# Will this change to a Trainium2 kernel pass its check?

The kernel runs 3 model parts in a row (siglip, confl, internlm) on the 8 cores of one Trainium2 chip. It is written with Tile and Bass and kept as a source tree under src/, which a build step joins into one file. The check builds it, runs it in the instruction-level simulator with the race detector on, and compares the outputs with a reference. The source before the change passes.

## The change

~~~diff
--- a/src/common/exchange.py
+++ b/src/common/exchange.py
@@ -58,6 +58,12 @@
     def grant_pieces(self, recv):
         for i, piece in enumerate(recv):
             self.grant(f"recv{i}", piece)
+    def mark(self):
+        sem = self._sem()
+        signal = self.cc.remote_sem_update_broadcast(sem, release=[])
+        inc = signal.ins.remote_sem_inc()
+        for _ in range(8):
+            self.cc.wait_inc(sem, inc // 8, block_collective=True)
     def claim(self, name):
         if name in self.credits:
             self.cc.wait_inc(*self.credits.pop(name), block_collective=True)
--- a/src/confl/ffn.py
+++ b/src/confl/ffn.py
@@ -14,6 +14,7 @@
     nc, s = e.nc, e.cf
     norm.center(e, x, xm, K, W, 1, s.h, s.sq[:, :, 0:W], [1, 2], {"x": src, "sq": s.sq}, AF.Silu, 5)
     arrived = e.X.centred(s.hall, s.rall, s.h, e.c.rs[:, 0:W])
+    e.X.mark()
     nc.gpsimd.tensor_scalar(s.xb[:], norm.spread(vec(s, f"b_{n}down"), W), 0.5, None, op0=OP.mult)
     nc.gpsimd.tensor_tensor(s.xb[:], s.xb[:], x, OP.add)
     return arrived
@@ -27,6 +28,7 @@
     s, b = e.cf, COL2["b_f1up"]
     f.up(e, s.hall, s.rall, K, s.f1up, FF, s.cols2[:, b : b + 4], AF.Silu, s.hid, [s.cols2])
     f.down(e, s.hid, FF, s.f1down, s.send, s.recv)
+    e.X.mark()
 def norm_second(e):
     s = e.cf
     arrived = normed(e, "f2", s.xf[:], s.xm, [s.xf, s.xm])
--- a/src/main.py
+++ b/src/main.py
@@ -10,7 +10,7 @@
 from src.siglip.config import SHARDS as SG_SHARDS
 from src.siglip.plan import ARRIVALS as SG_ARRIVALS, PLAN as SG_PLAN
 ALL = ("core_a", "core_b", "hbm")
-TRANSFERS = 40
+TRANSFERS = 47
 class Env:
     def __init__(self, tc, ins, outs):
         self.tc, self.nc, self.ins, self.outs = tc, tc.nc, ins, outs
--- a/src/schedule.py
+++ b/src/schedule.py
@@ -61,6 +61,7 @@
     cache.load_keys(e, range(9, 12))
     cf_qkv.qkv(e)
     arrived = cf_attn.attention(e)
+    e.X.mark()
     cf_proj.window(e)
     conv.bias(e)
     sg_ffn.turned(e)
--- a/src/siglip/attn.py
+++ b/src/siglip/attn.py
@@ -48,4 +48,5 @@
     }
     attn.attention(e, q, k, s.v, s.P, s.PT, s.top[:, 0:8], s.top[:, 8:16], send, DH, 0, windows, fill, tensors, (3, 7))
     e.X.scatter(s.mixr[:], s.mixs[:])
+    e.X.mark()
 
--- a/src/siglip/ffn.py
+++ b/src/siglip/ffn.py
@@ -37,6 +37,7 @@
 def down(e):
     s = e.sg
     f.down(e, s.hid, FF, s.wdown, s.send, s.recv)
+    e.X.mark()
 def total(e):
     s = e.sg
     def seed(ps, m0, size):
--- a/src/siglip/proj.py
+++ b/src/siglip/proj.py
@@ -13,5 +13,6 @@
     proj.project(e, K, W, [s.wo], s.xb, s.x1, s.xm, [0, 1, 2, 3, 4], used, recv=recv, bias=column(s, "b_v"), src=s.mixT)
     norm.center(e, s.x1, s.xm, K, W, 0, s.h, s.sq, [6, 7], {"x": [s.x1, s.xm], "sq": s.sq}, AF.Gelu_apprx_tanh, 5)
     e.X.centred(s.hall, s.rall, s.h, e.c.rs[:, 0:W])()
+    e.X.mark()
     nc.gpsimd.tensor_tensor(s.xb[:], s.x1[:], norm.spread(column(s, "b_down"), W), OP.add)
 
~~~

## Review

The change adds a mark method to src/common/exchange.py that broadcasts a semaphore update with an empty release list and waits on it eight times, and six places call it. How does exchange.py create semaphores, and how do its existing grant, claim and scatter methods use signals and waits?

~~~text
$ cat -n src/common/exchange.py | sed -n '1,80p'
1	from concourse import mybir
2	from concourse.replica_groups import get_cc_xor_peer_info
3	class Exchange:
4	    def __init__(self, tc, cc):
5	        self.tc, self.cc, self.used, self.credits = tc, cc, 0, {}
6	    def _sem(self):
7	        self.used += 1
8	        return self.cc.sems[self.used - 1]
9	    def gather(self, every, mine, hold=False):
10	        self.sent(every, mine)(hold)
11	    def sent(self, every, mine):
12	        sem = self._sem()
13	        inc = self.cc.remote_dma_broadcast_einops(every, mine, remote_sem=sem, repeat="R p f -> S p R f")
14	        return lambda hold=False: self.cc.wait_inc(sem, inc, acquire=[every], block_collective=hold)
15	    def scatter(self, recv, send):
16	        self.scattered(recv, send)()
17	    def scattered(self, recv, send):
18	        sem = self._sem()
19	        inc = self.cc.remote_dma_broadcast_einops(
20	            recv.rearrange("p r f -> p (r f)"), send.rearrange("p s f -> p (s f)"), remote_sem=sem, rearrange="R p (S f) -> S p (R f)", sizes={"S": 8}
21	        )
22	        return lambda hold=False: self.cc.wait_inc(sem, inc, acquire=[recv], block_collective=hold)
23	    def to_first(self, *parts):
24	        sems = [self._sem() for _ in parts]
25	        for arm in self.tc.SwitchCoreId([mybir.EngineType.Pool], n=128):
26	            r = arm.logical % 8
27	            for sem, (every, mine) in zip(sems, parts):
28	                to = {s: get_cc_xor_peer_info(arm.logical - r + s, s, node_id_4=arm.node_id_4) for s in every}
29	                if r in to:
30	                    self.cc.remote_dma(
31	                        every[r], mine, remote_sem=sem, pid=to[r].peer_pid, routing_id=to[r].peer_routing_id, dma_engine_mask=to[r].peer_dma_mask
32	                    )
33	                if r == 0:
34	                    self.cc.wait_inc(sem, sum(t.peer_dma_mask.bit_count() for t in to.values()), acquire=list(every.values()))
35	    def neighbours(self, recv, send):
36	        sem = self._sem()
37	        for arm in self.tc.SwitchCoreId([mybir.EngineType.Pool], n=128):
38	            r, came = arm.logical % 8, 0
39	            for side, peer in enumerate((r - 1, r + 1)):
40	                if peer in range(8):
41	                    to, back = (get_cc_xor_peer_info(arm.logical - r + s, r ^ peer, node_id_4=arm.node_id_4) for s in (r, peer))
42	                    self.cc.remote_dma(
43	                        recv[:, 1 - side, :], send[:, side, :], remote_sem=sem, pid=to.peer_pid, routing_id=to.peer_routing_id, dma_engine_mask=to.peer_dma_mask
44	                    )
45	                    came += back.peer_dma_mask.bit_count()
46	                else:
47	                    self.tc.nc.gpsimd.memset(recv[:, side, :], 0.0)
48	            self.cc.wait_inc(sem, came, acquire=[recv])
49	    def on_first(self, queue, body):
50	        engines = {"sync": [mybir.EngineType.SP], "scalar": [mybir.EngineType.Activation, mybir.EngineType.SP]}[queue]
51	        for arm in self.tc.SwitchCoreId(engines, n=128):
52	            if arm.logical % 8 == 0:
53	                body()
54	    def grant(self, name, *buffers):
55	        sem = self._sem()
56	        signal = self.cc.remote_sem_update_broadcast(sem, release=[b[:] for b in buffers])
57	        self.credits[name] = (sem, signal.ins.remote_sem_inc())
58	    def grant_pieces(self, recv):
59	        for i, piece in enumerate(recv):
60	            self.grant(f"recv{i}", piece)
61	    def claim(self, name):
62	        if name in self.credits:
63	            self.cc.wait_inc(*self.credits.pop(name), block_collective=True)
64	    def centred(self, halls, rall, h, rs):
65	        self.claim("hall")
66	        for every, mine in zip(halls, h):
67	            self.gather(every[:], mine[:].rearrange("p k t -> p (k t)"))
68	        return self.sent(rall[:], rs)
~~~

exchange.py gives each transfer the next entry of cc.sems, and grant records the increment that remote_sem_inc returns while claim waits for it once. The hazards so far are partial waits of inc // 8 that may be met by any core's increments, and the count of semaphores. Where are remote_sem_update_broadcast, remote_sem_inc, wait_inc and block_collective defined in the library?

~~~text
$ grep -rnE 'def remote_sem_update_broadcast|def remote_sem_inc|def wait_inc|block_collective|class RemoteSem|remote_sem_inc\b' lib/concourse
(library or docs, not printed)
~~~

The grep placed wait_inc at line 727 of lib/concourse/tile.py, remote_sem_update_broadcast at line 1256 there, and an open-sends message at line 656 of lib/concourse/open_sends.py. Does wait_inc accept partial counts, how does it order successive waits on one semaphore, and what does block_collective execute?

~~~text
$ cat -n lib/concourse/tile.py | sed -n '727,806p'
(library or docs, not printed)
~~~

The grep placed remote_sem_update_broadcast at line 1256 of lib/concourse/tile.py. What does it do with an empty release list, what does it put on the queue, and does it count against a limit of sends still open?

~~~text
$ cat -n lib/concourse/tile.py | sed -n '1256,1330p'
(library or docs, not printed)
~~~

tile.py showed that block_collective makes the marker a Pool wait holding later sends of the collective. Open are the slot supply, the partial counts and the ordering of waits. Where in src/ are TRANSFERS, mark's neighbours and the collective itself used, and how many times are normed, down and the other touched functions called?

~~~text
$ grep -rnE 'TRANSFERS|tc\.collective|Exchange\(|normed\(|e\.X\.|norm_first|norm_second|ffn\.(first|down|up)|cf_ffn|sg_ffn|sg_attn|sg_proj' src
src/main.py:13:TRANSFERS = 40
src/main.py:35:        with tc.collective(replica_groups=[list(range(8))], shared_outs=e.arrivals(), sems=TRANSFERS) as cc:
src/main.py:36:            e.X = Exchange(tc, cc)
src/main.py:38:            assert e.X.used == TRANSFERS, e.X.used
src/schedule.py:3:from src.confl import attn as cf_attn, conv, ffn as cf_ffn, last, load as cf_load, out as cf_out, proj as cf_proj, qkv as cf_qkv
src/schedule.py:5:from src.siglip import attn as sg_attn, ffn as sg_ffn, load as sg_load, proj as sg_proj, qkv as sg_qkv
src/schedule.py:15:    sg_ffn.bias(e)
src/schedule.py:17:    sg_attn.attention(e)
src/schedule.py:18:    sg_ffn.prepare(e)
src/schedule.py:19:    sg_proj.residual_in(e)
src/schedule.py:26:    sg_proj.project(e)
src/schedule.py:27:    sg_ffn.left(e)
src/schedule.py:34:    sg_ffn.up(e)
src/schedule.py:35:    sg_ffn.down(e)
src/schedule.py:38:    cf_ffn.prepare(e, "f1", e.cf.f1up, 5)
src/schedule.py:40:    sg_ffn.total(e)
src/schedule.py:42:    cf_ffn.norm_first(e)
src/schedule.py:49:    cf_ffn.first(e)
src/schedule.py:52:    cf_ffn.total(e)
src/schedule.py:53:    cf_qkv.normed(e)
src/schedule.py:66:    sg_ffn.turned(e)
src/schedule.py:70:    sg_ffn.send(e)
src/schedule.py:73:    sg_ffn.store_own(e)
src/schedule.py:81:    arrived = cf_ffn.norm_second(e)
src/schedule.py:86:    cf_ffn.residuals(e)
src/schedule.py:88:    sg_ffn.store(e)
src/internlm/attn.py:92:    e.X.gather(s.mall[:], s.mixT[:])
src/internlm/out.py:16:    e.X.on_first("scalar", lambda: e.nc.scalar.dma_start(out=e.outs[1][384:512, :], in_=e.il.rowsz[:]))
src/internlm/out.py:28:    e.X.to_first(proj.gathered(e.y[1], e.cf.yn[:]), ({r: s.yall[:, r, :] for r in range(1, 8)}, s.yall[:, 0, :]))
src/internlm/out.py:30:    e.X.on_first("sync", lambda: e.nc.sync.dma_start(out=e.outs[2][:, :], in_=e.il.yall[:].rearrange("p r f -> p (r f)")))
src/common/proj.py:73:    e.X.on_first(queue, body)
src/common/proj.py:76:    e.X.on_first(queue, lambda: getattr(e.nc, queue).dma_start(out=out[64:n, :], in_=y[64:n, :]))
src/common/ffn.py:29:    e.X.grant("hall", *halls, rs)
src/common/ffn.py:63:        e.X.claim(f"recv{i}")
src/common/ffn.py:64:        e.X.scatter(recv[i][:], piece[:])
src/confl/last.py:72:    e.X.scatter(s.recvz[:], s.sendz[:])
src/confl/last.py:101:        self.e.X.claim(f"recv{self.i}")
src/confl/last.py:102:        self.e.X.scatter(self.e.cf.recv[self.i][:], self.e.cf.send[self.i][:])
src/confl/last.py:163:    e.X.gather(s.zall[:], s.yz[:].rearrange("p m t -> p (m t)"), hold=True)
src/confl/attn.py:35:    return e.X.scattered(s.mixr[:], s.mixs[:])
(61 lines in all)
~~~

The lines of tile.py left open how the simulator treats a wait that several increments can satisfy, and how many slots a collective can take. Where does the library state the rules on wait values, the limit on increments or waits, and the race detector's treatment of semaphores?

~~~text
$ grep -rnE 'emaphore race|several increments|different increments|max_sem|MAX_SEM|NUM_SEM|num_sems|SEM_MAX|too many (sends|slots|semaphores)|ring (is )?full|open sends|MAX_OPEN' lib/concourse
(library or docs, not printed)
~~~

The greps show the collective takes sems=TRANSFERS with an assert that used equals TRANSFERS (src/main.py:35-38), and two norm calls, norm_first and norm_second, at schedule.py:42 and 81. What does open_sends.py refuse, and how does a signal or an executing wait bear on it?

~~~text
$ cat -n lib/concourse/open_sends.py | sed -n '600,672p'
(library or docs, not printed)
~~~

open_sends.py is being read for what it refuses; separately the order of calls in the schedule decides what each mark waits behind. What stands between the calls at schedule.py:10 to 90, and is any of them held in an arm that only some cores run?

~~~text
$ cat -n src/schedule.py | sed -n '10,89p'
10	    sg_qkv.head(e)
11	    e.pid_pool = e.nc.gpsimd.partition_id()
12	    sg_load.weights(e)
13	    cf_load.weights_ffn1(e, "up")
14	    consts.edges(e)
15	    sg_ffn.bias(e)
16	    cf_load.rows(e)
17	    sg_attn.attention(e)
18	    sg_ffn.prepare(e)
19	    sg_proj.residual_in(e)
20	    keep_warm(e, 4, 3)
21	    e.stream.sent(e.sg.mixs)
22	    cf_load.weights_ffn1(e, "down")
23	    cache.load_keys(e, range(0, 4))
24	    cf_load.rows_more(e)
25	    il_load.rows(e)
26	    sg_proj.project(e)
27	    sg_ffn.left(e)
28	    cf_load.taps(e)
29	    cf_load.diagonals(e, range(0, 2))
30	    e.stream.sent(e.sg.h0, e.sg.h1)
31	    cf_load.weights_qkv(e)
32	    cache.load_values(e, range(0, 1))
33	    cache.load_keys(e, range(4, 8))
34	    sg_ffn.up(e)
35	    sg_ffn.down(e)
36	    cf_load.vectors(e)
37	    il_load.vectors(e)
38	    cf_ffn.prepare(e, "f1", e.cf.f1up, 5)
39	    cf_load.rotary(e)
40	    sg_ffn.total(e)
41	def confl(e):
42	    cf_ffn.norm_first(e)
43	    cf_load.diagonals(e, range(2, 5))
44	    cache.turn_keys(e, range(0, 4), by_act=True, fill=2)
45	    e.stream.sent(e.cf.h0, e.cf.h1, e.c.rs)
46	    cf_load.weights_out(e)
47	    il_load.angles(e)
48	    cache.load_keys(e, range(8, 9))
49	    cf_ffn.first(e)
50	    cf_qkv.prepare(e)
51	    cache.turn_keys(e, range(4, 7), by_act=True)
52	    cf_ffn.total(e)
53	    cf_qkv.normed(e)
54	    cf_qkv.halo(e)
55	    cache.turn_keys(e, range(7, 9), by_act=True, fill=5)
56	    cf_load.diagonals(e, range(5, 8))
57	    e.stream.sent(e.cf.h0, e.cf.h1)
58	    cf_load.weights_pw1(e, 0)
59	    cf_load.weights_pw1(e, 1)
60	    cf_load.weights_pw2(e, 1)
61	    cache.load_keys(e, range(9, 12))
62	    cf_qkv.qkv(e)
63	    arrived = cf_attn.attention(e)
64	    cf_proj.window(e)
65	    conv.bias(e)
66	    sg_ffn.turned(e)
67	    cache.turn_keys(e, (9, 10, 11))
68	    arrived()
69	    cf_qkv.release(e)
70	    sg_ffn.send(e)
71	    cf_proj.project(e)
72	    e.stream.sent(e.cf.mixs)
73	    sg_ffn.store_own(e)
74	    cf_load.weights_pw2(e, 0)
75	    cache.load_keys(e, range(12, 16))
76	    cf_load.weights_ffn2(e)
77	    conv.gate(e)
78	    il_load.weights_qkv(e)
79	    conv.taps(e)
80	    conv.finish(e)
81	    arrived = cf_ffn.norm_second(e)
82	    cache.turn_keys(e, (13, 12, 15, 14))
83	    il_qkv.merge(e, range(6))
84	    il_qkv.products(e, (6, 7))
85	    arrived(hold=True)
86	    cf_ffn.residuals(e)
87	    e.stream.came(e.cf.rall)
88	    sg_ffn.store(e)
89	    keep_warm(e, 5, 1)
~~~

The refusal at open_sends.py:653-656 concerns ring resets under sends whose completion is counted through local_sem, and the schedule shows each touched call outside arms, on every core in one order. What decides the rest is how the race detector judges a wait for one eighth of a count. What do the docs say about semaphore races and about waits that a partial count satisfies?

~~~text
$ grep -rnE '[Ss]emaphore.{0,60}race|race.{0,80}semaphore|partial (count|wait)|ambiguous|remote_sem_inc|intermediate (count|value)|which increment|any of the increments|remote_wait_inc' docs
(library or docs, not printed)
~~~

The docs are being searched for race rules; the count itself must also be known. Where does the library state the increments that a broadcast signal gives on each core, and the race detector's messages on a semaphore wait?

~~~text
$ grep -rnE 'race.{0,50}semaphore|[Ss]emaphore.{0,50} race|[Rr]ace detector.{0,80}(sem|wait|increment)|def remote_wait_inc|(sem|wait|increment).{0,60}race detector' lib/concourse
(library or docs, not printed)
~~~

The docs search found no line on how a wait met by several signals is judged; docs/trainium-docs/engines/05-dma-engines.md:152 says, of a DMA that is complete at 16 counts, that a smaller count does not show which bytes landed. The other search pointed to lib/concourse/race_detector.py:1 and integration.py:438. Which conditions does race_detector.py report for a wait that a part of the concurrent increments can meet?

~~~text
$ grep -rnE 'RaceCondition\(|raise |race_type|f?"[^"]*(ambigu|not ordered|unordered|concurrent|different|could|may be|several|multiple|semaphore)[^"]*"|# .*(ambigu|concurrent|partial|intermediate|determin|remote)|^def |^class |    def ' lib/concourse/race_detector.py
(library or docs, not printed)
~~~

That search found one line, race_detector.py:28, a comment on fields, and did not show the conditions; the file's opening at line 1 describes semaphore-based synchronization. What does its opening say about the ordering model, in particular about a wait for less than the whole of several cores' increments?

~~~text
$ cat -n lib/concourse/race_detector.py | sed -n '1,80p'
(library or docs, not printed)
~~~

The opening of race_detector.py did not show the rule: lines 3 to 11 say the detector is in Rust and re-export a SemaphoreRace type. Still open are the rule for partial waits, the value of inc and the supply of 47 slots. Which outcome does the check give for a mark that waits eight times for inc // 8 on one slot?

## Verdict

1. The change adds Exchange.mark: one fresh slot, one broadcast signal with an empty release, then eight executing waits for inc // 8 each. Before, grant and claim (exchange.py:54-63) waited once for the whole remote_sem_inc.
2. Memory: mark names no buffer and the diff moves no tile. The Pool order does change, since tile.py:745-749 makes each wait hold the collective's later sends, signals and waits.
3. Queue order: schedule.py:10-89 shows the calls at one level, outside core arms, and mark sends its signal before its waits. The wait placed before arrived() at schedule.py:68 counts another slot than the scatter at confl/attn.py:35. A cycle is therefore unlikely, although the scheduled order was not read.
4. Ring resets: open_sends.py:653-656 refuses a ring reset that may come under a send whose completion is counted through local_sem, where GpSimd does not wait out that count along each path; mark passes no local_sem.
5. Slots: main.py:38 asserts used equals TRANSFERS. Five single marks and likely two through normed make 7, and 40 + 7 = 47. The limit on slots was not read and is open.
6. The risk that weighs most: the signals of the cores likely reach the slot unordered among themselves. The first wait asks for one eighth, so any core's increment can likely meet it, and so on up to the last wait, which alone takes the whole count. race_detector.py:11 names a SemaphoreRace type, but its rule is in Rust and was not read, nor was inc. This stays open and is weighed as firing: semaphore race.

Forecast: semaphore race.

## The check

~~~text
tile_stack_siglip_confl_internlm.py: 37 modules, 2139 lines
E   concourse.bass_interp.WorkerRaceCondition: Worker process crashed during simulation: 2 (exit code 1), 4 (exit code 1)
E   Worker 2 raised bass_rust.SemaphoreRace: core 3 (I-954) increments semaphore 138:collective_1_88 from 2 to 4 and is ordered neither after Pool (I-956)'s wait for it >= 2 nor after core 1 (I-954) (incremented it to 2), which that wait counted: on hardware it may land first and be what that wait saw instead.
E   (The other workers' errors are in this exception's `raised`, and on stderr.)
1 failed
~~~

## Finding the cause

The check raised SemaphoreRace: core 3's increment from 2 to 4 on slot 138 is ordered neither after the Pool wait for 2 nor after core 1's increment, so each sender adds 2. Which lines of src/ use mark, inc or inc // 8, and does another loop take a fraction of a count?

~~~text
$ grep -rnE '\.mark\(|inc // 8|def mark|wait_inc\(|range\(8\)' src
src/main.py:35:        with tc.collective(replica_groups=[list(range(8))], shared_outs=e.arrivals(), sems=TRANSFERS) as cc:
src/schedule.py:64:    e.X.mark()
src/internlm/plan.py:29:    **{f"w{k}": (W_B + 8192 + 1024 * k, [128, 512], BF) for k in range(8)},
src/internlm/cache.py:35:        e.stream.load(e.il.V[c], [(e.il.V[c][:, m, :], past[8 * c + m]) for m in range(8)])
src/internlm/qkv.py:32:        for k in range(8):
src/internlm/qkv.py:54:        made_v = pe(part(1, 384, 512, range(8)))
src/internlm/out.py:10:        for k in range(8):
src/common/arena.py:22:        self.bank = [nc.alloc_psum_tensor(f"bank{i}", [128, 512], F32) for i in range(8)]
src/common/attn.py:87:        for i in range(8):
src/common/ffn.py:82:            for r in range(8):
src/common/ffn.py:91:        for r in range(8):
src/common/exchange.py:14:        return lambda hold=False: self.cc.wait_inc(sem, inc, acquire=[every], block_collective=hold)
src/common/exchange.py:22:        return lambda hold=False: self.cc.wait_inc(sem, inc, acquire=[recv], block_collective=hold)
src/common/exchange.py:34:                    self.cc.wait_inc(sem, sum(t.peer_dma_mask.bit_count() for t in to.values()), acquire=list(every.values()))
src/common/exchange.py:40:                if peer in range(8):
src/common/exchange.py:48:            self.cc.wait_inc(sem, came, acquire=[recv])
src/common/exchange.py:61:    def mark(self):
src/common/exchange.py:65:        for _ in range(8):
src/common/exchange.py:66:            self.cc.wait_inc(sem, inc // 8, block_collective=True)
src/common/exchange.py:69:            self.cc.wait_inc(*self.credits.pop(name), block_collective=True)
src/confl/last.py:53:            for m in range(8):
src/confl/last.py:128:        for r in range(8):
src/confl/attn.py:29:    windows = [(4 + w // 4, w % 4, 4, 64 * w, WW) for w in range(8)]
src/confl/plan.py:26:    **{f"diag{k}": (MID + 3840 * k, [128, 15, 128], BF) for k in range(8)},
src/confl/ffn.py:17:    e.X.mark()
src/confl/ffn.py:31:    e.X.mark()
src/siglip/proj.py:16:    e.X.mark()
src/siglip/attn.py:51:    e.X.mark()
src/siglip/ffn.py:40:    e.X.mark()
~~~

The search over src/ lists the callers of mark and the waits; the log may name further slots or values. Which other semaphores, cores or wait values does the whole check.log report?

~~~text
$ grep -rnE 'SemaphoreRace|RaceCondition|increments semaphore|exchange.py|AssertionError|wait_inc' check.log
31:bass_rust.SemaphoreRace: core 3 (I-954) increments semaphore 138:collective_1_88 from 2 to 4 and is ordered neither after Pool (I-956)'s wait for it >= 2 nor after core 1 (I-954) (incremented it to 2), which that wait counted: on hardware it may land first and be what that wait saw instead.
45:bass_rust.SemaphoreRace: Pool (I-956) waits for semaphore $138 collective_1_88 >= 2, which can be met by core 1 (I-954) (incremented it to 2) and also by core 3 (I-954) (incremented it to 4): on hardware the wait may pass after either.
59:E   concourse.bass_interp.WorkerRaceCondition: Worker process crashed during simulation: 2 (exit code 1), 4 (exit code 1)
60:E   Worker 2 raised bass_rust.SemaphoreRace: core 3 (I-954) increments semaphore 138:collective_1_88 from 2 to 4 and is ordered neither after Pool (I-956)'s wait for it >= 2 nor after core 1 (I-954) (incremented it to 2), which that wait counted: on hardware it may land first and be what that wait saw instead.
~~~

check.log:31 and 45 name the one slot 138 and the wait for 2, which core 1 or core 3 can meet. The search showed exchange.py:65-66 as the one place in src/ that waits for a fraction, and the seven marks share it. Does one wait for the whole count in mark let the check pass?

The check names slot 138 collective_1_88: the Pool wait I-956 for at least 2 can be met by core 1's increment to 2 and also by core 3's increment, here from 2 to 4. The broadcast in mark adds 2 from each sender, and nothing orders the senders. The loop that the change added at exchange.py:65-66 waits for inc // 8 at a time, so its first wait ends at 2, after whichever core lands first; the later waits of the loop short of the total are likely open in the same way. A wait for the whole of inc is met only when every sender's increments have landed, so no order among the senders matters. The claim at line 69 waits for its whole count in this form.

~~~diff
--- a/src/common/exchange.py
+++ b/src/common/exchange.py
@@ -62,8 +62,7 @@
         sem = self._sem()
         signal = self.cc.remote_sem_update_broadcast(sem, release=[])
         inc = signal.ins.remote_sem_inc()
-        for _ in range(8):
-            self.cc.wait_inc(sem, inc // 8, block_collective=True)
+        self.cc.wait_inc(sem, inc, block_collective=True)
     def claim(self, name):
         if name in self.credits:
             self.cc.wait_inc(*self.credits.pop(name), block_collective=True)
~~~

The check likely passes: each mark keeps its slot, its signal and a Pool wait that holds the later sends, and that wait now takes the full count, which no single sender can meet. A further message from another mark stays possible, since the first error ended the run.

~~~text
tile_stack_siglip_confl_internlm.py: 37 modules, 2138 lines
Relative error of output 0 in the simulator: 3.686e-03
Relative error of output 1 in the simulator: 5.297e-03
Relative error of output 2 in the simulator: 6.355e-03
1 passed
~~~

## Why

In src/common/exchange.py, mark sent one broadcast signal on a fresh slot and then waited eight times on Pool, each time for inc // 8. The failed run raised SemaphoreRace on semaphore 138, collective_1_88: Pool's wait for at least 2 could be met by core 1's increment to 2 and also by core 3's, which that run counted from 2 to 4. The patch replaced only the loop, by one wait for inc, and the check passed. The messages name one semaphore and the wait for 2, so the runs do not show which other partial waits would also have been reported.

In these runs, waiting in mark for eighths of the broadcast's count failed, while one wait for the whole count held, as claim waits before the change and in the version that passed.

Read before the verdict: src/common/exchange.py:1-80, lib/concourse/tile.py:727-806, lib/concourse/tile.py:1256-1330, lib/concourse/open_sends.py:600-672, src/schedule.py:10-89, lib/concourse/race_detector.py:1-80.
